# Will this change to a Trainium2 kernel pass its check?

The kernel runs 3 model parts in a row (nemotron, olmoe, olmo) on the 8 cores of one Trainium2 chip. It is written with Tile and Bass and kept as a source tree under src/, which a build step joins into one file. The check builds it, runs it in the instruction-level simulator with the race detector on, and compares the outputs with a reference. The source before the change passes.

## The change

~~~diff
--- a/src/common/order.py
+++ b/src/common/order.py
@@ -14,11 +14,10 @@
     def section(self, name, done):
         return self.tc.tile_critical(name=name, done=done)
 class Relay:
-    def __init__(self, L, done, one_count):
+    def __init__(self, L, done):
         self.nc, self.done = L.nc, done
-        self.ready, *moved = L.signals.take(2 if one_count else 3)
-        self.moved = [moved[0], moved[-1]]
-        self.count = dict.fromkeys((self.ready, *moved), 0)
+        self.ready, *self.moved = L.signals.take(3)
+        self.count = dict.fromkeys((self.ready, *self.moved), 0)
     def _counts(self, inst, sem):
         inst.then_inc(sem, 1)
         self.count[sem] += 1
@@ -32,10 +31,10 @@
     def pe_waits(self, k, moves):
         self.nc.tensor.wait_ge(self.moved[k], moves)
 @contextmanager
-def relay(L, name, read=(), moved=(), one_count=False):
+def relay(L, name, read=(), moved=()):
     done = {}
     with L.signals.section(name, done):
-        yield (one := Relay(L, done, one_count))
+        yield (one := Relay(L, done))
         done[one.ready, one.count.pop(one.ready)] = list(read)
         for sem, count in one.count.items():
             if count:
--- a/src/common/stream.py
+++ b/src/common/stream.py
@@ -1,7 +1,7 @@
 from typing import Any, NamedTuple
 from src.common.base import BF16, KIB
 from src.common.order import hold
-BESIDE = KIB
+BESIDE = 2 * KIB
 class Load(NamedTuple):
     tile: Any
     source: Any
--- a/src/nemotron/loads.py
+++ b/src/nemotron/loads.py
@@ -1,6 +1,6 @@
 from src.common.activations import norm_table
 from src.common.base import BF16, F32, N_CORES
-from src.common.stream import Load, cut
+from src.common.stream import BESIDE, Load, cut
 from src.nemotron.config import D, HEADS, KT, ROT, T, TH, TQ, XB, XC
 def by_partition(w):
     return w.rearrange("(b p c) f -> p b c f", b=XB, p=128)
@@ -43,7 +43,7 @@
     wd = L.ins["w_down"].rearrange("(i p) f -> p i f", p=128)[:, :, g * 1024 : (g + 1) * 1024]
     every, L.w["w_down", g] = [], []
     for k, area in enumerate(areas):
-        loads, slices = cut(area, f"wd{g}{k}", wd[:, 3 * k : 3 * k + 3], [3])
+        loads, slices = cut(area, f"wd{g}{k}", wd[:, 3 * k : 3 * k + 3], [3], BESIDE)
         every += loads
         L.w["w_down", g] += slices
     L.wd_tiles[g] = [one.tile for one in every]
~~~

## Review

The diff drops one_count from Relay, doubles BESIDE in src/common/stream.py and passes BESIDE to cut in src/nemotron/loads.py. Which lines of src/ name one_count, relay, BESIDE or cut, and so which callers and memory splits does the change reach?

~~~text
$ grep -rnE 'one_count|relay\(|BESIDE|\bcut\(|import.*\b(cut|relay)\b' src
src/nemotron/down.py:3:from src.common.order import relay
src/nemotron/down.py:31:    with relay(L, f"n_down{g}", read=(*L.wd_tiles[g], *L.hid), moved=(part, *banks)) as by_hand:
src/nemotron/loads.py:3:from src.common.stream import Load, cut
src/nemotron/loads.py:25:            some, slices = cut(L.sb.w_qkv, f"{name}{b}", by_partition(L.ins[name])[:, b], [n] * (XC // n))
src/nemotron/loads.py:31:    loads, L.w["w_o"] = zip(*(cut(L.sb.w_o, f"wo{h}", wo[h], [N_CORES]) for h in range(HEADS)))
src/nemotron/loads.py:39:    loads, slices = cut(L.sb.w_up, f"wu{n}_{lo}", wu[n][:, lo:hi], [hi - lo])
src/nemotron/loads.py:46:        loads, slices = cut(area, f"wd{g}{k}", wd[:, 3 * k : 3 * k + 3], [3])
src/common/stream.py:4:BESIDE = KIB
src/common/stream.py:13:def cut(area, name, source, sizes, piece=None):
src/common/order.py:17:    def __init__(self, L, done, one_count):
src/common/order.py:19:        self.ready, *moved = L.signals.take(2 if one_count else 3)
src/common/order.py:35:def relay(L, name, read=(), moved=(), one_count=False):
src/common/order.py:38:        yield (one := Relay(L, done, one_count))
src/olmoe/experts.py:4:from src.common.order import relay
src/olmoe/experts.py:29:    with relay(L, "e_gather", moved=(L.x2, L.take, L.gm)) as by_hand:
src/olmoe/loads.py:2:from src.common.stream import BESIDE, Load, cut, rows_of
src/olmoe/loads.py:9:        loads += [Load(tile, rows[g], tile[g::2], BESIDE) for g in range(2)]
src/olmoe/loads.py:13:    loads, L.w["w_o"] = cut(L.sb.w_o, "wo", L.ins["w_o"].rearrange("(h p) c -> p h c", h=HL), [1] * HL, BESIDE)
src/olmoe/loads.py:19:        some, L.w[name, e, c] = cut(area, f"{name}{e}_{c}", half, [8], BESIDE)
src/olmoe/loads.py:26:        some, rows = cut(L.sb.w_down, f"wd{x}", rows_of(L.ins["w_down"][x], 4), sizes, BESIDE)
src/olmo/mlp.py:4:from src.common.order import relay
src/olmo/mlp.py:63:    with relay(L, "o_finish_down", read, moved) as by_hand:
src/olmo/loads.py:1:from src.common.stream import BESIDE, cut, rows_of
src/olmo/loads.py:6:        some, L.w[name] = cut(L.sb.w_qkv, name, rows_of(L.ins[name], DC), [DC], BESIDE)
src/olmo/loads.py:11:    loads, slices = zip(*(cut(area, f"{name}{g}", cache[g], [NJ], BESIDE) for g in groups))
src/olmo/loads.py:22:    loads, L.w["w_o"] = cut(L.sb.w_o, "w_o", rows_of(L.ins["w_o"], DC), [DC], BESIDE)
src/olmo/loads.py:27:            some, chunks = cut(L.sb.gate_up, f"{name}{k}", rows, [4], BESIDE)
src/olmo/loads.py:35:        loads, blocks = cut(L.sb.w_down, f"wd{half}", src, [2, 2] if half == 0 else [2, 1, 1], BESIDE)
~~~

The grep listed relay calls in src/nemotron/down.py, src/olmoe/experts.py and src/olmo/mlp.py, none passing one_count on the printed line, and BESIDE uses in src/olmoe/loads.py and src/olmo/loads.py. How do cut and the load queue in src/common/stream.py use the piece value?

~~~text
$ cat -n src/common/stream.py | sed -n '1,60p'
1	from typing import Any, NamedTuple
2	from src.common.base import BF16, KIB
3	from src.common.order import hold
4	BESIDE = KIB
5	class Load(NamedTuple):
6	    tile: Any
7	    source: Any
8	    part: Any = None
9	    piece: int | None = None
10	    def start(self, queue):
11	        kw = {} if self.piece is None else {"max_dma_last_dim": self.piece}
12	        return queue.dma_start(out=self.tile[:] if self.part is None else self.part, in_=self.source, **kw)
13	def cut(area, name, source, sizes, piece=None):
14	    loads, slices, at = [], [], 0
15	    for n in sizes:
16	        tile = area.tile([source.shape[0], n, *source.shape[2:]], BF16, f"{name}_{at}")
17	        loads.append(Load(tile, source[:, at : at + n], piece=piece))
18	        slices += [tile[:, i] for i in range(n)]
19	        at += n
20	    return loads, slices
21	def rows_of(weight, k):
22	    return weight.rearrange("(p k) n -> p k n", k=k)
23	class Stream:
24	    LANES = 8
25	    def __init__(self, tc):
26	        self.tc, self.nc = tc, tc.nc
27	        self.lanes = [tc.alloc_semaphore(f"lane{k}") for k in range(self.LANES)]
28	        self.loads, self.last = 0, {}
29	    def load(self, name, loads, after=()):
30	        done, count = {}, {}
31	        with self.tc.tile_critical(name=f"load_{name}", done=done) as section:
32	            for load in loads:
33	                lane = self.lanes[self.loads % self.LANES]
34	                self.loads += 1
35	                if before := count.get(lane, 0):
36	                    self.nc.sync.wait_ge(lane, before)
37	                count[lane] = before + 16
38	                load.start(self.nc.sync).then_inc(lane, 16)
39	                done[lane, count[lane]] = [load.tile]
40	                self.last[lane] = load.tile
41	        for one in after:
42	            hold(self.tc, section, one, "DMA engines reserved for an exchange")
43	    def small(self, name, loads):
44	        sem = self.tc.alloc_semaphore(f"small_{name}")
45	        tiles = list({id(load.tile): load.tile for load in loads}.values())
46	        with self.tc.tile_critical(name=f"small_{name}", done={(sem, 16 * len(loads)): tiles}):
47	            for load in loads:
48	                load.start(self.nc.scalar).then_inc(sem, 16)
49	    def landed(self):
50	        return list(self.last.values())
~~~

Load.start at src/common/stream.py lines 11-12 passes piece as max_dma_last_dim; Stream.load, lines 31-39, expects 16 per load, counting each lane from zero in each section. Next, the Relay hunk: how do take, section, relay and hold in src/common/order.py hand out semaphores, and what does one_count=False already select?

~~~text
$ cat -n src/common/order.py | sed -n '1,60p'
1	from contextlib import contextmanager
2	from concourse import mybir
3	def hold(tc, inst, one, reason):
4	    sync = mybir.DependencyInfo(mybir.DependencyClass.Sync, mybir.DependencyReason.DATA)
5	    tc.add_manual_dep(inst, one.ins.name, sync, reason=reason)
6	def let_go(tc, inst, one, reason):
7	    tc.declare_no_dep(inst.ins, one.ins, reason=reason)
8	class Signals:
9	    def __init__(self, tc, n=4):
10	        self.tc = tc
11	        self.sems = [tc.alloc_semaphore(f"signal{k}") for k in range(n)]
12	    def take(self, n):
13	        return self.sems[:n]
14	    def section(self, name, done):
15	        return self.tc.tile_critical(name=name, done=done)
16	class Relay:
17	    def __init__(self, L, done, one_count):
18	        self.nc, self.done = L.nc, done
19	        self.ready, *moved = L.signals.take(2 if one_count else 3)
20	        self.moved = [moved[0], moved[-1]]
21	        self.count = dict.fromkeys((self.ready, *moved), 0)
22	    def _counts(self, inst, sem):
23	        inst.then_inc(sem, 1)
24	        self.count[sem] += 1
25	    def made(self, last):
26	        self._counts(last, self.ready)
27	    def move(self, k, needs, run, tiles=()):
28	        (self.nc.vector, self.nc.scalar)[k].wait_ge(self.ready, needs)
29	        self._counts(run(), self.moved[k])
30	        if tiles:
31	            self.done[self.moved[k], self.count[self.moved[k]]] = list(tiles)
32	    def pe_waits(self, k, moves):
33	        self.nc.tensor.wait_ge(self.moved[k], moves)
34	@contextmanager
35	def relay(L, name, read=(), moved=(), one_count=False):
36	    done = {}
37	    with L.signals.section(name, done):
38	        yield (one := Relay(L, done, one_count))
39	        done[one.ready, one.count.pop(one.ready)] = list(read)
40	        for sem, count in one.count.items():
41	            if count:
42	                done[sem, count] = [*done.get((sem, count), ()), *moved]
~~~

With one_count false, line 19 of src/common/order.py already takes three semaphores and line 20 keeps two moved ones, as the change does; semaphores are shared by index 0 upwards. From the grep: how does src/nemotron/down.py call relay, what does it move, and is w_down read under it?

~~~text
$ cat -n src/nemotron/down.py | sed -n '1,60p'
1	from src.common.base import BF16, N_CORES
2	from src.common.exchange import SLICES
3	from src.common.order import relay
4	from src.common.pe import copy_by
5	from src.nemotron.config import FF_T, T
6	TRANSFERS = 4
7	LATE_TRANSFERS = 1
8	def make_room(L):
9	    L.recv = [L.sb.recv.tile([128, N_CORES, T], BF16, f"recv{g}") for g in range(2)]
10	    return L.recv
11	def make_late_room(L):
12	    L.recv.append(L.sb.recv_late.tile([128, N_CORES, T], BF16, "recv2"))
13	    return L.recv[2:]
14	def contract(L):
15	    for g in range(2):
16	        L.xchg.scatter(L.recv[g][:], down(L, g, L.sb.part, "down")[:], SLICES, untracked=True)
17	def contract_last(L):
18	    L.part_last = down(L, 2, L.sb.part_late, "down_late")
19	def send_last(L):
20	    L.xchg.scatter(L.recv[2][:], L.part_last[:], SLICES)
21	def down(L, g, area, banks):
22	    nc, w = L.nc, L.w["w_down", g]
23	    part, banks = area.tile([128, N_CORES, T], BF16, f"part{g}"), [L.ps(banks) for _ in range(4)]
24	    def out(c):
25	        return banks[c % 4][:, c // 4 * 256 : c // 4 * 256 + T]
26	    def mm(c, i):
27	        return nc.tensor.matmul(
28	            out(c), lhsT=w[i][:, c * 128 : (c + 1) * 128], rhs=L.hid[i][:],
29	            start=i == 0 and c < 4, stop=i == FF_T - 1, skip_group_check=True,
30	        )
31	    with relay(L, f"n_down{g}", read=(*L.wd_tiles[g], *L.hid), moved=(part, *banks)) as by_hand:
32	        for i in range(6):
33	            for c in range(N_CORES):
34	                mm(c, i)
35	        for c in range(N_CORES):
36	            if c >= 4:
37	                by_hand.pe_waits(c % 2, (c - 4) // 2 + 1)
38	            for i in range(6, FF_T):
39	                last = mm(c, i)
40	            by_hand.made(last)
41	        for c in range(N_CORES):
42	            by_hand.move(c % 2, c + 1, lambda: copy_by(nc, c)(out=part[:, c, :], in_=out(c)))
43	    return part
~~~

src/nemotron/down.py line 31 passes L, a name, read and moved, and lines 22 and 28 read w_down slices, so Relay behaves alike there. The piece size is open now. From src/common/stream.py line 11: how does max_dma_last_dim divide a transfer?

~~~text
$ grep -rnE 'max_dma_last_dim|DMA_MAX|max_last_dim|last_dim' lib/concourse
(library or docs, not printed)
~~~

That grep pointed to lib/concourse/bass_core_rust.pyi line 749, a default for the argument, and the mybir.pyi lines 508 and 530; those lines do not show how pieces form. Do the pages in docs/ state how a transfer is split, its unit, and any limit on descriptors?

~~~text
$ grep -rnE 'max_dma_last_dim|MAX_DMA_LAST_DIM|descriptors? (per|of|each|limit)|512 bytes|64 ?Ki?B' docs
(library or docs, not printed)
~~~

The docs grep pointed to docs/trainium-docs/engines/05-dma-engines.md lines 156 and 163: for trn2 the page has a transfer started from nc.sync or nc.scalar never complete once any engine it uses is given over 65,535 descriptors on the read side or on the write side, with the semaphore's descriptor in the count, and it lets a descriptor move a single unbroken stretch of the innermost dimension. What unit applies, and do doubled pieces approach or recede from that stall?

~~~text
$ cat -n docs/trainium-docs/engines/05-dma-engines.md | sed -n '150,176p'
(library or docs, not printed)
~~~

The docs page counts that limit in descriptors per engine and names many short runs, few engines and certain long rows as ways to reach it; those lines do not give the unit of max_dma_last_dim. Where a run is cut, doubled pieces likely mean fewer descriptors. From the first grep: does the relay at src/olmoe/experts.py line 29 use the moved semaphores in a way the new list changes?

~~~text
$ cat -n src/olmoe/experts.py | sed -n '1,60p'
1	from src.common.activations import gated, norm_table, silu, silu_table
2	from src.common.base import BF16, F32
3	from src.common.norms import inverse_rms
4	from src.common.order import relay
5	from src.common.pe import in_banks, keep_warm, times_gain, transposed
6	from src.olmoe.config import CAP, D, DT, F, T, TEAM, XC
7	from src.olmoe.loads import down_loads
8	from src.olmoe.routing import slot_scales
9	WAIT_UP = 8
10	def gather(L):
11	    gather_tokens(L)
12	    token_rms(L)
13	    L.ps_g, L.ps_u = (L.ps(name, [128, F]) for name in ("gate", "up"))
14	    L.ps_last = [L.ps("last", [128, F // 2]) for _ in range(2)]
15	    gate_up_half(L, 0)
16	def expand(L):
17	    L.stream.load("e_down", down_loads(L))
18	    slot_scales(L)
19	    gate_up_half(L, 1, wait=WAIT_UP)
20	    hidden(L)
21	    exchange_hidden(L)
22	def feature_columns(L, k):
23	    c, j = divmod(k, 8)
24	    return L.x2[:, 1024 * c + j : 1024 * (c + 1) : 8]
25	def gather_tokens(L):
26	    nc = L.nc
27	    L.hT = [L.sb.early.tile([128, 4, XC * CAP], BF16, f"hT{n}") for n in range(4)]
28	    banks, move = [L.ps("gather", [128, 4, 128]) for _ in range(4)], times_gain(L, L.gm, 4)
29	    with relay(L, "e_gather", moved=(L.x2, L.take, L.gm)) as by_hand:
30	        for n, (ps, hT) in enumerate(zip(banks, L.hT)):
31	            for i in range(4):
32	                mm = nc.tensor.matmul(
33	                    ps[:, i], lhsT=feature_columns(L, 4 * n + i), rhs=L.take[:], start=True, stop=True
34	                )
35	            by_hand.made(mm)
36	            by_hand.move(0, n + 1, lambda: move(n, hT[:], ps[:]), tiles=(hT, ps))
37	def token_rms(L):
38	    nc = L.nc
39	    L.rstd2 = L.sb.const.tile([T, 1], F32, "rstd2")
40	    inverse_rms(nc, L.rstd2[:], L.x2[:], L.sb.junk.tile([T, D], BF16, "sq_junk2")[:], L.eps)
41	    silu_table(nc)
42	    L.x2_cols = L.sb.late.tile([T, DT], BF16, "x2_cols")
43	    nc.scalar.copy(out=L.x2_cols[:], in_=L.own.place_in_team(L.x2, DT, TEAM))
44	def gate_up_half(L, c, wait=0):
45	    for n, (ps, name) in enumerate(((L.ps_g, "w_gate"), (L.ps_u, "w_up"))):
46	        if n:
47	            keep_warm(L, wait)
48	        alone = [(j, XC - 1, h) for h in range(2) for j in range(8)] if n and c else []
49	        order = [(j, e, h) for j in range(8) for e in range(XC) for h in range(2)]
50	        for j, e, h in [x for x in order if x not in alone] + alone:
51	            s, split = slice(CAP * e, CAP * (e + 1)), n == 1 and e == XC - 1
52	            if h and not split:
53	                continue
54	            cols = slice(F // 2 * h, F // 2 * (h + 1)) if split else slice(0, F)
55	            L.nc.tensor.matmul(
56	                (L.ps_last[h] if split else ps)[s, :],
57	                lhsT=L.hT[2 * c + j // 4][:, j % 4, s], rhs=L.w[name, e, c][j][:, cols],
58	                start=(c == 0 and j == 0), stop=(c == 1 and j == 7),
59	            )
60	def hidden(L):
~~~

src/olmoe/experts.py lines 29-36 move with index 0 alone, and passed no one_count, so moved[1] stays at count zero in either version and line 41 of order.py skips it. From the first grep: does the relay at src/olmo/mlp.py line 63 pass read and moved positionally, with anything after?

~~~text
$ cat -n src/olmo/mlp.py | sed -n '40,90p'
40	def silu_product(L, half):
41	    ps, sg = L.ps_gu[half], L.sg[:, half, :]
42	    silu(L.nc, sg, ps[:B, :])
43	    gated(L.nc, L.hid[half][:], ps[64 : 64 + B, :], sg)
44	def transpose_hidden(L, half):
45	    blocks = [L.hid[half][:, f:HC:FH] for f in range(FH)]
46	    move = lambda _, out, ps: copy_by(L.nc, 1 - half)(out=out, in_=ps)
47	    in_banks(L, "hidt", L.hidt[half][:], FH, transposed(L, blocks, L.c.ident[:B, :B]), BF16, move)
48	def rows_of_z(L, n, q):
49	    return L.ps_z[n][q][64 * n : 64 * n + B, :].rearrange("b (s k) -> b s k", k=128)
50	def down_block(L, half, f, q):
51	    for n in range(2):
52	        last = L.nc.tensor.matmul(
53	            rows_of_z(L, n, q), L.hidt[half][:, f, :], L.w["w_down"][half][f][:, n, q],
54	            start=half == f == 0, stop=half == 1 and f == FH - 1,
55	        )
56	    return last
57	def down(L, blocks):
58	    for f in blocks:
59	        for q in range(2):
60	            down_block(L, 0, f, q)
61	def finish_down(L):
62	    read, moved = (L.hidt[1], *L.down_tiles[1]), (L.z_mine[1], L.ps_z[0][1], L.ps_z[1][1])
63	    with relay(L, "o_finish_down", read, moved) as by_hand:
64	        for q in range(2):
65	            for f in range(FH):
66	                last = down_block(L, 1, f, q)
67	            by_hand.made(last)
68	        for n in range(2):
69	            for q in range(2):
70	                move = lambda: copy_by(L.nc, n)(out=L.z_mine[q][:, 4 * n : 4 * n + 4, :], in_=rows_of_z(L, n, q))
71	                by_hand.move(n, q + 1, move, () if q else (L.z_mine[0], L.ps_z[n][0]))
~~~

src/olmo/mlp.py line 63 passes name, read and moved with nothing after, so all three relay calls used the false default. The piece size on w_down remains. From the diff hunk: what tile shapes do the wd cuts around src/nemotron/loads.py line 46 have, and which order places them?

~~~text
$ cat -n src/nemotron/loads.py | sed -n '20,75p'
20	    norm_table(nc)
21	def k_q_v(L):
22	    loads = []
23	    for name, n in (("w_k", XC), ("w_q", 4), ("w_v", XC)):
24	        for b in range(XB):
25	            some, slices = cut(L.sb.w_qkv, f"{name}{b}", by_partition(L.ins[name])[:, b], [n] * (XC // n))
26	            loads += some
27	            L.w.setdefault(name, []).extend(slices)
28	    return loads
29	def out_proj(L):
30	    wo = L.ins["w_o"].rearrange("(r h p) f -> h p r f", r=N_CORES, h=HEADS)
31	    loads, L.w["w_o"] = zip(*(cut(L.sb.w_o, f"wo{h}", wo[h], [N_CORES]) for h in range(HEADS)))
32	    return sum(loads, [])
33	def norm2_gains(L):
34	    names = ("g_m", "b_m")
35	    L.gb2_rows = [L.sb.work.tile([KT, 128], BF16, f"{name}_rows") for name in names]
36	    return [Load(t, L.ins[name][:].rearrange("(k p) -> k p", p=128)) for t, name in zip(L.gb2_rows, names)]
37	def up_proj(L, n, lo, hi):
38	    wu = L.ins["w_up"].rearrange("(r n p) f -> n p r f", r=N_CORES, n=3)
39	    loads, slices = cut(L.sb.w_up, f"wu{n}_{lo}", wu[n][:, lo:hi], [hi - lo])
40	    L.w["w_up"] |= {(n, r): one for r, one in zip(range(lo, hi), slices)}
41	    return loads
42	def down_proj(L, g, areas):
43	    wd = L.ins["w_down"].rearrange("(i p) f -> p i f", p=128)[:, :, g * 1024 : (g + 1) * 1024]
44	    every, L.w["w_down", g] = [], []
45	    for k, area in enumerate(areas):
46	        loads, slices = cut(area, f"wd{g}{k}", wd[:, 3 * k : 3 * k + 3], [3])
47	        every += loads
48	        L.w["w_down", g] += slices
49	    L.wd_tiles[g] = [one.tile for one in every]
50	    return every
51	def load_first(L):
52	    L.w, L.wd_tiles = {"w_up": {}}, {}
53	    L.stream.load("n_first", k_q_v(L) + out_proj(L) + up_proj(L, 0, 0, 2))
54	    L.stream.load("n_gains", norm2_gains(L))
55	def load_second(L):
56	    L.stream.load("n_second", up_proj(L, 0, 2, 4) + up_proj(L, 0, 4, 5), L.xchg.sent(L.mix_all[1]))
57	def load_third(L, behind):
58	    cuts = [(0, 5, 6), (0, 6, 8)] + [(n, r, r + 2) for n in (1, 2) for r in range(0, N_CORES, 2)]
59	    loads = [up_proj(L, *one) for one in cuts] + [down_proj(L, g, [L.sb.w_down] * 3) for g in range(2)]
60	    L.stream.load("n_third", sum(loads, []), behind)
61	def load_last(L):
62	    L.stream.load("n_last", down_proj(L, 2, (L.sb.w_down_late, L.sb.w_down_late, L.sb.w_down_last)))
~~~

Line 43 of src/nemotron/loads.py gives runs of 1024 BF16 elements, and line 46 keeps areas, shapes and order; only the piece is new. The earlier grep pointed to lib/concourse/bass_core_rust.pyi line 749. Is that argument in elements or bytes, and does its text state a bound or refusal?

~~~text
$ cat -n lib/concourse/bass_core_rust.pyi | sed -n '725,775p'
(library or docs, not printed)
~~~

The piece reaches olmoe transfers too, because the first grep showed BESIDE in src/olmoe/loads.py lines 9 to 26. Which tile shapes do those transfers have there?

~~~text
$ cat -n src/olmoe/loads.py | sed -n '1,40p'
1	from src.common.base import BF16
2	from src.common.stream import BESIDE, Load, cut, rows_of
3	from src.olmoe.config import DC, HL, KT, XC, XT
4	def qkv_loads(L, names):
5	    loads = []
6	    for n in names:
7	        tile = L.sb.w_qkv.tile([128, KT, DC], BF16, n)
8	        rows = L.ins[n].rearrange("(g u k) n -> g u k n", g=2, k=KT)
9	        loads += [Load(tile, rows[g], tile[g::2], BESIDE) for g in range(2)]
10	        L.w[n] = [tile[:, k] for k in range(KT)]
11	    return loads
12	def out_loads(L):
13	    loads, L.w["w_o"] = cut(L.sb.w_o, "wo", L.ins["w_o"].rearrange("(h p) c -> p h c", h=HL), [1] * HL, BESIDE)
14	    return loads
15	def half_loads(L, c, name, area, experts=range(XC)):
16	    loads = []
17	    for e in experts:
18	        half = L.ins[name][e].rearrange("(c p j) f -> c p j f", c=2, j=8)[c]
19	        some, L.w[name, e, c] = cut(area, f"{name}{e}_{c}", half, [8], BESIDE)
20	        loads += some
21	    return loads
22	def down_loads(L):
23	    loads, L.w["w_down"] = [], []
24	    for x in range(XT):
25	        sizes = [4] if x < XT - 1 else [2, 2]
26	        some, rows = cut(L.sb.w_down, f"wd{x}", rows_of(L.ins["w_down"][x], 4), sizes, BESIDE)
27	        loads += some
28	        L.w["w_down"].append(rows)
29	    return loads
30	def load_ahead(L):
31	    L.w = {}
32	    L.stream.load("e_q", qkv_loads(L, ("w_q",)))
33	def load_behind(L, ready):
34	    L.stream.load("e_kv", qkv_loads(L, ("w_k", "w_v")), ready)
35	def load_half_0(L):
36	    loads = out_loads(L)
37	    for name in ("w_gate", "w_up"):
38	        loads += half_loads(L, 0, name, L.sb.half_0)
39	    L.stream.load("e_half_0", loads)
40	def load_gate_1(L):
~~~

The stub at line 749 gave the argument without a unit or bound, so the unit stays open; src/olmoe/loads.py lines 4-29 showed tiles of unchanged shape, loaded in two parts at line 9 and whole through cut, with BESIDE as last argument. No hazard was seen; the piece size stays open. Does the changed kernel pass the check?

## Verdict

1. The change removes one_count from Relay, doubles BESIDE, and gives the three-block w_down transfers in src/nemotron/loads.py line 46 a piece.
2. Semaphores: the grep over src/ shows one_count in order.py alone, and relay called at down.py 31, experts.py 29 and mlp.py 63. Those calls pass L, name, read and moved at most, so the default False already took three semaphores (order.py 19-20). pe_waits at down.py 37 and the moves at down.py 42 and mlp.py 71 keep two separate counts. experts.py 36 uses index 0 only; order.py 41 skips the zero count. No count gains an increment. Closed.
3. Memory: BESIDE reaches cut and Load as piece, which stream.py 11 hands to dma_start as max_dma_last_dim. The tile at stream.py 16 does not depend on it. No bytes move. Closed.
4. Load waits: stream.py 36-39 adds 16 per load whatever the piece, and the done entry names the same tile. Closed.
5. Descriptors: the DMA page ties the stall, for nc.sync and nc.scalar on trn2, to an engine whose descriptors for reads or for writes, the semaphore's one counted in, exceed 65,535. Doubled pieces likely make no more. For w_down, line 43 gives runs of 1024 BF16 elements, 2048 bytes, so a piece of 2 * KIB likely cuts nothing.
6. Still open: the unit of the piece, the value of KIB, and whether Tile's scheduler orders instructions by transfer cost; the last could expose an order elsewhere. This risk weighs most, and likely comes out harmless.

Forecast: passes.

## The check

~~~text
tile_stack_nemotron_olmoe_olmo.py: 49 modules, 2716 lines
Relative error of output 0 in the simulator: 6.282e-03
Relative error of output 1 in the simulator: 7.242e-03
Relative error of output 2 in the simulator: 8.831e-03
1 passed
~~~

## What the pass rests on

The check passed, so the changed kernel passes. The change's Relay keeps two moved counts, one per moving engine (order.py lines 28 and 33 before the change). What does the check report when both engines share one moved semaphore?

In Relay, three semaphores keep the vector moves (index 0) and the scalar moves (index 1) on separate counts. In down.py line 37 the tensor engine waits for moved[c % 2] to reach (c - 4) // 2 + 1, which the line 42 moves of one engine alone raise, vector for even c and scalar for odd c. With one shared semaphore, the wait for count 1 at c = 4 can be met by the vector move of c = 0 or the scalar move of c = 1. Nothing orders those two increments, so the race detector should report a semaphore race.

~~~diff
--- a/src/common/order.py
+++ b/src/common/order.py
@@ -16,7 +16,8 @@
 class Relay:
     def __init__(self, L, done):
         self.nc, self.done = L.nc, done
-        self.ready, *self.moved = L.signals.take(3)
+        self.ready, moved = L.signals.take(2)
+        self.moved = [moved, moved]
         self.count = dict.fromkeys((self.ready, *self.moved), 0)
     def _counts(self, inst, sem):
         inst.then_inc(sem, 1)
~~~

The build likely succeeds and the simulated run stops with a SemaphoreRace on signal1, likely at the tensor engine's wait in n_down0, because increments by vector and scalar moves can both meet it.

~~~text
tile_stack_nemotron_olmoe_olmo.py: 49 modules, 2717 lines
E   concourse.bass_interp.WorkerRaceCondition: Worker process crashed during simulation: 1 (exit code 1), 2 (exit code 1), 3 (exit code 1), 4 (exit code 1), 5 (exit code 1), 6 (exit code 1), 7 (exit code 1), 8 (exit code 1)
E   Worker 1 raised bass_rust.SemaphoreRace: PE (I-2059) waits for semaphore $110 signal1 >= 1, which can be met by DVE (I-2075) (incremented it to 1) and also by Activation (I-2077) (incremented it to 2): on hardware the wait may pass after either.
E   (The other workers' errors are in this exception's `raised`, and on stderr.)
1 failed
~~~

## Why

In src/common/order.py, one_count defaulted to False and the three relay calls (src/nemotron/down.py line 31, src/olmoe/experts.py line 29, src/olmo/mlp.py line 63) left it so; Relay therefore took three semaphores before the change and takes three after it. The tensor engine's wait at down.py line 37 is thus met by increments of one moving engine, vector or scalar. When both engines shared signal1, worker 1 reported a SemaphoreRace: PE waiting for signal1 >= 1 could be met by DVE or by Activation. The BESIDE edits reach the piece of a load and leave tile shapes and the 16 per load alone; the passing run includes them, but no run isolates them. In these runs, separate moved counts for the two engines held, and one shared count failed.

Read before the verdict: src/common/stream.py:1-60, src/common/order.py:1-60, src/nemotron/down.py:1-60, docs/trainium-docs/engines/05-dma-engines.md:150-176, src/olmoe/experts.py:1-60, src/olmo/mlp.py:40-90, src/nemotron/loads.py:20-75, lib/concourse/bass_core_rust.pyi:725-775, src/olmoe/loads.py:1-40.
